# Will this change to a Trainium2 kernel pass its check?

The kernel runs 3 model parts in a row (mamba780, stable3, mt5d) on the 8 cores of one Trainium2 chip. It is written with Tile and Bass and kept as a source tree under src/, which a build step joins into one file. The check builds it, runs it in the instruction-level simulator with the race detector on, and compares the outputs with a reference. The source before the change passes.

## The change

~~~diff
--- a/src/mt5d/ffn.py
+++ b/src/mt5d/ffn.py
@@ -17,9 +17,9 @@
     nc.vector.tensor_tensor(out=g1[:], in0=ps[:, 2:, :], in1=roots, op=ALU.mult)
     d["hid"] = kit.sbuf("d.hid", [128, 2, T], BF16)
     nc.vector.scalar_tensor_tensor(out=d["hid"][:], in0=g3[:], scalar=0.5, in1=g1[:], op0=ALU.mult, op1=ALU.mult)
-def send_hidden(kit, d):
+def send_hidden(kit, d, *more):
     d["every"] = kit.sbuf("d.all", [128, 8, 2 * T], BF16)
-    gather(kit, (d["every"][:], d["hid"][:].rearrange("p i t -> p (i t)"), "R p c -> S p R c"))
+    gather(kit, (d["every"][:], d["hid"][:].rearrange("p i t -> p (i t)"), "R p c -> S p R c"), *more)
 def down(kit, d):
     every = d["every"]
     ps = kit.bank(1, "d_down", [T, OUT])
--- a/src/mt5d/memory.py
+++ b/src/mt5d/memory.py
@@ -21,7 +21,7 @@
 def values(kit, d, r):
     if r == 0:
         d["vm"] = kit.sbuf("d.vm", [128, RT, MINE], BF16)
-    ps = kit.bank((3, 6, 7)[r % 3], f"vm_ps{r}", [128, MINE])
+    ps = kit.bank(2 + r % 3, f"vm_ps{r}", [128, MINE])
     over_k(kit, ps[:], [d["memT"][:, k, 128 * r : 128 * r + 128] for k in range(KD)], [d["w_cv"][:, k, :] for k in range(KD)])
     (kit.nc.vector.tensor_copy if r % 2 else kit.nc.scalar.copy)(d["vm"][:, r, :], ps[:])
 
--- a/src/schedule.py
+++ b/src/schedule.py
@@ -63,13 +63,11 @@
     qkv.fresh(kit, s)
     attention(kit, s, d)
     memory.transposed(kit, d)
-    memory.keys(kit, d, 0)
-    warm_bank(kit, 4, 4)
+    warm_bank(kit, 4, 6)
     stable_out.output(kit, s, 0)
     gather(kit, stable_out.send_y(kit, s, 0))
-    memory.keys(kit, d, 1)
-    for r in range(5):
-        memory.values(kit, d, r)
+    for half in range(2):
+        memory.keys(kit, d, half)
 def attention(kit, s, d):
     for name in ("S", "G", "P", "pn", "dg"):
         s[name] = {}
@@ -119,8 +117,9 @@
     selfattn.softmax(kit, d)
     selfattn.mixed(kit, d)
     stream.send_heads(kit, d, "d.all")
-    stable_out.output(kit, s, 1)
-    warm_bank(kit, 2, 10)
+    for r in range(5):
+        memory.values(kit, d, r)
+    warm_bank(kit, 2, 8)
     kit.stream.hold(stream.add_heads(kit, d, d["w_o"]))
     mt5d_loads.outward(kit, d, "co")
     out.store(kit, y0[:, :1536])
@@ -132,8 +131,9 @@
     cross.queries(kit, d)
     warm_bank(kit, 3, 2)
     cross.attend(kit, d)
-    stream.send_heads(kit, d, "d.all2", stable_out.send_y(kit, s, 1))
-    warm_bank(kit, 2, 20)
+    stream.send_heads(kit, d, "d.all2")
+    stable_out.output(kit, s, 1)
+    warm_bank(kit, 2, 4)
     stream.add_heads(kit, d, d["w_co"])
     warm_bank(kit, 2, 4)
     stream.turned(kit, d, stream.copied(kit, d), "g_m")
@@ -142,7 +142,7 @@
     ffn.project(kit, d)
     stream.roots_row(kit, d)
     ffn.hidden(kit, d)
-    ffn.send_hidden(kit, d)
+    ffn.send_hidden(kit, d, stable_out.send_y(kit, s, 1))
     warm_bank(kit, 2, 20)
     ffn.down(kit, d)
     stable_out.store(kit, s, 1)
~~~

## Review

No result stands before this one. The change moves memory.keys, memory.values, stable_out.output and send_y, and puts the value banks at 2 to 4. What do the rest of attention and the following mt5d function call, and in which order?

~~~text
$ cat -n src/schedule.py | sed -n '80,155p'
80	    mt5d_loads.memory(kit, d)
81	    mt5d_loads.heads(kit, d, "ck", "cv")
82	    scores.softmax(kit, s, 0)
83	    warm_bank(kit, 0, 8)
84	    keys.units(kit, s, 36, 64)
85	    loads.values(kit, s, 0)
86	    values.spread(kit, s, 0)
87	    scores.scores(kit, s, 1)
88	    loads.values(kit, s, 2)
89	    for part in range(2):
90	        loads.out_weights(kit, s, part)
91	    keys.units(kit, s, 64, 68)
92	    scores.softmax(kit, s, 1)
93	    warm_bank(kit, 0, 8)
94	    keys.units(kit, s, 68, 82)
95	    values.spread(kit, s, 1)
96	    keys.units(kit, s, 82, 96)
97	    mt5d_loads.heads(kit, d, "q", "k", "v", "cq")
98	    scores.scores(kit, s, 2)
99	    scores.softmax(kit, s, 2)
100	    for block in range(2):
101	        values.summed(kit, s, block)
102	    values.spread(kit, s, 2)
103	    values.summed(kit, s, 2)
104	    stable_out.gather_mix(kit, s)
105	def mt5d(kit, s, d, y0):
106	    y1 = s["every0"][:].rearrange("p r c -> p (r c)")
107	    stream.turned(kit, d, y1, "g_a")
108	    kit.stream.hold(d["hT_done"])
109	    mt5d_loads.outward(kit, d, "o")
110	    mt5d_loads.hidden(kit, d)
111	    mt5d_loads.down(kit, d)
112	    stream.roots(kit, d, [y1[:, :384], y1[:, 384:]])
113	    warm_bank(kit, 4, 3)
114	    selfattn.project(kit, d)
115	    stream.roots_row(kit, d)
116	    stream.begin(kit, d, y1)
117	    selfattn.scores(kit, d)
118	    warm_bank(kit, 1, 10)
119	    selfattn.softmax(kit, d)
120	    selfattn.mixed(kit, d)
121	    stream.send_heads(kit, d, "d.all")
122	    stable_out.output(kit, s, 1)
123	    warm_bank(kit, 2, 10)
124	    kit.stream.hold(stream.add_heads(kit, d, d["w_o"]))
125	    mt5d_loads.outward(kit, d, "co")
126	    out.store(kit, y0[:, :1536])
127	    stable_out.store(kit, s, 0)
128	    warm_bank(kit, 2, 3)
129	    stream.turned(kit, d, stream.copied(kit, d), "g_c")
130	    stream.roots(kit, d, stream.halves(d))
131	    warm_bank(kit, 3, 3)
132	    cross.queries(kit, d)
133	    warm_bank(kit, 3, 2)
134	    cross.attend(kit, d)
135	    stream.send_heads(kit, d, "d.all2", stable_out.send_y(kit, s, 1))
136	    warm_bank(kit, 2, 20)
137	    stream.add_heads(kit, d, d["w_co"])
138	    warm_bank(kit, 2, 4)
139	    stream.turned(kit, d, stream.copied(kit, d), "g_m")
140	    stream.roots(kit, d, stream.halves(d))
141	    warm_bank(kit, 3, 3)
142	    ffn.project(kit, d)
143	    stream.roots_row(kit, d)
144	    ffn.hidden(kit, d)
145	    ffn.send_hidden(kit, d)
146	    warm_bank(kit, 2, 20)
147	    ffn.down(kit, d)
148	    stable_out.store(kit, s, 1)
149	    ffn.finish(kit, d)
150	def run(kit):
151	    m, s, d = {}, {"raw_k": {}, "raw_v": {}, "kT": {}, "ps": {}, "win": {}}, {"w_down": {}}
152	    with kit.tc.manual_schedule(engines=ORDERED):
153	        start(kit, m, s)
154	        y0 = kit.sbuf("s.y0", [128, 2560], BF16)
155	        mamba780(kit, m, s, d, y0[:, :1536])
~~~

Lines 105 to 149 show mt5d from the turn of y1 to ffn.finish: the values calls move behind send_heads at line 121 and output of half 1 behind the one at line 135. The schedule lines did not show the files' layout. Which files does src hold, so that the placement of buffers and banks can be found?

~~~text
$ wc -l src/*
    1 src/NAME
  206 src/build.py
   22 src/common/arena.py
   42 src/common/consts.py
    6 src/common/exchange.py
   15 src/common/kit.py
   18 src/common/matmul.py
   16 src/common/norms.py
    4 src/common/order.py
   17 src/common/plan.py
   17 src/common/pointwise.py
   22 src/common/section.py
    8 src/common/softmax.py
   23 src/common/stream.py
   12 src/common/types.py
   12 src/main.py
   18 src/mamba780/config.py
   49 src/mamba780/decay.py
   81 src/mamba780/intake.py
   22 src/mamba780/mix.py
   26 src/mamba780/out.py
   33 src/mamba780/plan.py
   31 src/mamba780/project.py
   12 src/mt5d/config.py
   48 src/mt5d/cross.py
   37 src/mt5d/ffn.py
   33 src/mt5d/loads.py
   26 src/mt5d/memory.py
   38 src/mt5d/plan.py
   48 src/mt5d/selfattn.py
   69 src/mt5d/stream.py
  157 src/schedule.py
   17 src/stable3/config.py
   35 src/stable3/keys.py
   27 src/stable3/loads.py
   53 src/stable3/norm.py
   21 src/stable3/out.py
   46 src/stable3/plan.py
   47 src/stable3/qkv.py
   53 src/stable3/scores.py
   40 src/stable3/values.py
 1508 total
~~~

The listing shows plan.py per section. Where does the mt5d plan put d.memT, d.vm and d.all, and what lies over them?

~~~text
$ cat -n src/mt5d/plan.py | sed -n '1,38p'
1	from src.common.plan import ACTS, KT0, KT1, KT2, V0, V1, V2, WIN
2	_A = ACTS + 23328
3	SBUF = {
4	    "d.mem": (KT0 + 20480, 7680),
5	    "d.memT": (KT1 + 20480, 7680),
6	    "d.w_ck": (KT0 + 28160, 2304),
7	    "d.w_cv": (KT0 + 30464, 2304),
8	    "d.kmT": (KT1 + 28160, 3840),
9	    "d.vm": (V2 + 15360, 1920),
10	    "d.w_q": (V2, 2304),
11	    "d.w_k": (V2 + 2304, 2304),
12	    "d.w_v": (V2 + 4608, 2304),
13	    "d.w_cq": (V2 + 6912, 2304),
14	    "d.w_gu": (V2 + 9216, 6144),
15	    "d.w_o": (KT2, 12288),
16	    "d.w_co": (KT2 + 12288, 12288),
17	    "d.w_down": (V0, 3072),
18	    "d.down": (V0 + 3072, 192),
19	    "d.downs": (V0 + 3264, 1536),
20	        "d.xn": (WIN + 3072, 1536),
21	    "d.hT": (WIN + 4608, 1152),
22	    "d.qT": (WIN + 5760, 576),
23	    "d.kT": (WIN + 6336, 576),
24	    "d.v": (WIN + 6912, 384),
25	    "d.s": (WIN + 7296, 1152),
26	    "d.p": (WIN + 8448, 3840),
27	    "d.pT": (WIN + 12288, 2880),
28	    "d.mixT": (WIN + 15168, 384),
29	    "d.hid": (WIN + 15552, 384),
30	    "d.y": (WIN + 15936, 1536),
31	    **{f"d.g{i}": (WIN + 17472 + 768 * i, 768) for i in range(4)},
32	    "d.junk": (WIN + 20544, 768),
33	    "d.R": (WIN + 21312, 384),
34	    "d.all": (ACTS, 3072),
35	    "d.all2": (ACTS + 3072, 3072),
36	    "d.small": (_A, 512),
37	    "d.gain_rows": (ACTS + 19936, 1536),
38	}
~~~

The same question holds for the other section whose tiles move in time: where does the stable3 plan put the tiles of output and send_y?

~~~text
$ cat -n src/stable3/plan.py | sed -n '1,46p'
1	from src.common.plan import ACTS, KT0, KT1, KT2, V0, V1, V2, WIN
2	PIECE = 5120
3	_A = ACTS + 6880
4	SBUF = {
5	    "s.kT0": (KT0, 32768),
6	    "s.kT1": (KT1, 32768),
7	    "s.kT2": (KT2, 32768),
8	    "s.w_q": (KT2, 12800),
9	    "s.w_k": (KT2 + 12800, 12800),
10	    "s.xn": (KT2 + 25600, 3072),
11	    "s.hT": (KT2 + 28672, 3840),
12	    **{f"s.k{i}": (V1 + PIECE * i, PIECE) for i in range(4)},
13	    **{f"s.k{4 + i}": (V0 + PIECE * i, PIECE) for i in range(4)},
14	    **{f"s.k{8 + i}": (V2 + PIECE * i, PIECE) for i in range(4)},
15	    "s.w_v": (V1, 12800),
16	    **{f"s.win{i}": (WIN + 4096 * i, 4096) for i in range(3)},
17	    "s.pm": (WIN + 12288, 4096),
18	    "s.qwin": (WIN + 16512, 7136),
19	    "s.pick": (KT2 + 25600, 3072),
20	    **{f"s.v{i}": (at, 4 * PIECE) for i, at in enumerate((V0, V1, KT1))},
21	    "s.w_next": (KT0, 6144),
22	    "s.w_rest": (KT0 + 6144, 14336),
23	    "s.all": (ACTS, 6144),
24	    "s.y0": (_A, 5120),
25	    "s.every1": (V2, 3584),
26	    "s.q": (_A + 5120, 640),
27	    "s.k": (_A + 5760, 640),
28	    "s.v": (_A + 6400, 640),
29	    "s.knT": (_A + 7040, 768),
30	    "s.vn": (_A + 7808, 480),
31	    "s.turn": (_A + 8288, 768),
32	    "s.raw": (_A + 9056, 512),
33	    "s.p": (_A + 9568, 1024),
34	    "s.diag0": (_A + 8288, 256),
35	    "s.diag1": (ACTS + 17472, 256),
36	    "s.diag2": (ACTS + 23840, 256),
37	    "s.o": (_A + 10848, 160),
38	    "s.mixT": (_A + 11008, 768),
39	    "s.res": (_A + 11776, 640),
40	    "s.y0_": (_A + 12416, 192),
41	    "s.y1_": (_A + 12608, 448),
42	    "s.every0": (_A + 13056, 1536),
43	    "s.rows": (_A + 14592, 1024),
44	    "s.turn_row": (_A + 15616, 64),
45	    "s.small": (_A + 15680, 768),
46	}
~~~

The moved output and send_y of half 1 need their own lines. Which tiles and banks do output, send_y and store use, and what do they read?

~~~text
$ cat -n src/stable3/out.py | sed -n '1,21p'
1	from src.common.exchange import gather
2	from src.common.matmul import over_k
3	from src.common.types import ALU, BF16
4	from src.stable3.config import NEXT, REST, B, E, H
5	def gather_mix(kit, s):
6	    s["all"] = kit.sbuf("s.all", [E, 8, H, B], BF16)
7	    gather(kit, (s["all"][:].rearrange("e r h b -> e r (h b)"), s["mixT"][:].rearrange("e h b -> e (h b)"), "R p c -> S p R c"))
8	def output(kit, s, part):
9	    name, width, at = (("w_next", NEXT, 0), ("w_rest", REST, NEXT))[part]
10	    every, w = s["all"], s[name]
11	    ps = kit.bank(2 + part, f"y1_ps{part}", [B, width])
12	    last = over_k(kit, ps[:], [every[:, k // H, k % H, :] for k in range(32)], [w[:, k, :] for k in range(32)])
13	    y = s[f"y{part}"] = kit.sbuf(f"s.y{part}_", [B, width], BF16)
14	    kit.nc.vector.tensor_tensor(out=y[:], in0=ps[:], in1=s["res"][:, at : at + width], op=ALU.add)
15	    return last
16	def send_y(kit, s, part):
17	    s[f"every{part}"] = kit.sbuf(f"s.every{part}", [B, 8, (NEXT, REST)[part]], BF16)
18	    return s[f"every{part}"][:], s[f"y{part}"][:], "R p c -> S p R c"
19	def store(kit, s, part):
20	    lo, width = ((0, NEXT), (8 * NEXT, REST))[part]
21	    kit.nc.sync.dma_start(out=kit.outs[1][:, lo : lo + 8 * width], in_=s[f"every{part}"][:].rearrange("p r c -> p (r c)"))
~~~

Some calls around the moved ones lie in mt5d/stream.py. What do send_heads, add_heads, turned and roots touch?

~~~text
$ cat -n src/mt5d/stream.py | sed -n '1,69p'
1	from src.common import norms
2	from src.common.exchange import gather
3	from src.common.matmul import over_k, transposes
4	from src.common.types import ALU, BF16, F32
5	from src.mt5d.config import EPS, KD, PAIRS, D, T
6	HALF = D // 2
7	def small(kit, name, width, at, dtype=F32):
8	    return kit.sbuf("d.small", [128, width], dtype, part=at)
9	def begin(kit, d, x):
10	    d["x"] = kit.bank(6, "d_stream", [T, 2, 512])[:, :, :HALF]
11	    for i in range(2):
12	        kit.nc.tensor.matmul(d["x"][:, i, :], lhsT=kit.consts.ident[:T, :T], rhs=x[:, HALF * i : HALF * i + HALF], start=True, stop=True)
13	def halves(d):
14	    return [d["x"][:, i, :] for i in range(2)]
15	def turned(kit, d, x, gain):
16	    nc = kit.nc
17	    d["hT"] = kit.sbuf("d.hT", [128, KD, T], BF16)
18	    flat = kit.bank(0, "d_x_t", [128, KD, 128], BF16)
19	    cols = x.rearrange("t (p k) -> t k p", k=KD)
20	    d["hT_done"] = transposes(kit, flat[:, :, :], [cols[:, k, :] for k in range(KD)], kit.consts.ident)
21	    for k0, k1 in ((0, 3), (3, KD)):
22	        scale = d[gain][:, k0:k1].unsqueeze(2).to_broadcast([128, k1 - k0, T])
23	        nc.vector.tensor_tensor(out=d["hT"][:, k0:k1, :], in0=flat[:, k0:k1, :T], in1=scale, op=ALU.mult)
24	def roots(kit, d, parts):
25	    ms, rs = small(kit, "ms", 2, 96)[:T, :], small(kit, "rs", 1, 128)[:T, :]
26	    junk = kit.sbuf("d.junk", [T, HALF], BF16)
27	    norms.mean_square_act(kit, parts, junk[:], [ms[:, 0:1], ms[:, 1:2]], D)
28	    norms.inverse_root(kit, rs, ms[:, 0:1], EPS, ms[:, 1:2])
29	    d["rs"] = rs
30	def roots_row(kit, d):
31	    ps = kit.bank(5, "d_roots", [128, T])
32	    d["R"] = kit.sbuf("d.R", [128, T], F32)
33	    kit.nc.tensor.matmul(ps[:], lhsT=d["rs"].to_broadcast([T, 128]), rhs=kit.consts.ident32[:T, :T], start=True, stop=True)
34	    kit.nc.scalar.copy(d["R"][:], ps[:])
35	def copied(kit, d):
36	    x = kit.sbuf("d.xn", [T, D], BF16)
37	    for i, part in enumerate(halves(d)):
38	        kit.nc.vector.tensor_copy(x[:, HALF * i : HALF * i + HALF], part)
39	    return x[:]
40	def head_rows(h):
41	    return slice(64 * (h % 2), 64 * (h % 2) + 64), h // 2
42	def across(kit, bank, w, right, width):
43	    ps = kit.bank(bank, f"across{bank}", [128, 2, width])
44	    for slot, (lo, n) in enumerate(((0, 128), (128, 64))):
45	        over_k(kit, ps[:n, slot, :], [w[:, k, lo : lo + n] for k in range(KD)], right)
46	    return ps
47	def split(kit, out, ps, scale=None):
48	    nc, width = kit.nc, ps.shape[2]
49	    if scale is None:
50	        nc.vector.tensor_copy(out[:, 0::2, :], ps[:64, :, :])
51	        nc.scalar.copy(out[:, 1, :], ps[64:, 0, :])
52	    else:
53	        nc.vector.tensor_tensor(out=out[:, 0::2, :], in0=ps[:64, :, :], in1=scale[:64, :].unsqueeze(1).to_broadcast([64, 2, width]), op=ALU.mult)
54	        nc.vector.tensor_tensor(out=out[:, 1, :], in0=ps[64:, 0, :], in1=scale[64:, :], op=ALU.mult)
55	def take(kit, d, out):
56	    d["mixT"] = kit.sbuf("d.mixT", [128, 2, T], BF16)
57	    kit.nc.gpsimd.memset(d["mixT"][64:, 1, :], 0.0)
58	    kit.nc.vector.tensor_copy(d["mixT"][:, 0, :], out[:, 0, :])
59	    kit.nc.scalar.copy(d["mixT"][:64, 1, :], out[:64, 1, :])
60	def send_heads(kit, d, place, *more):
61	    d["every"] = kit.sbuf(place, [128, 8, 2 * T], BF16)
62	    gather(kit, (d["every"][:], d["mixT"][:].rearrange("p s t -> p (s t)"), "R p c -> S p R c"), *more)
63	def add_heads(kit, d, w):
64	    every = d["every"]
65	    left = [every[:, 2 * i, :T] for i in range(PAIRS)] + [every[:64, 2 * i, T:] for i in range(PAIRS)]
66	    for half, out in enumerate(halves(d)):
67	        cols = slice(HALF * half, HALF * half + HALF)
68	        step = over_k(kit, out, left, [w[:, 0, i, cols] for i in range(PAIRS)] + [w[:64, 1, i, cols] for i in range(PAIRS)], first=False)
69	    return step
~~~

The stable3 plan puts s.all at ACTS with 6144 bytes, and the mt5d plan puts d.all at ACTS and d.all2 at ACTS + 3072 with 3072 bytes each; output reads s.all. Open hazards: that overlap, banks 2 to 4, d.memT and d.w_cv living longer, s.every1 over V2, and two sends in one gather. The schedule runs under manual_schedule(engines=ORDERED), so the issue order decides who can wait on whom. Which engines does ORDERED hold?

~~~text
$ cat -n src/common/types.py | sed -n '1,12p'
1	from concourse import bass, mybir
2	BF16 = mybir.dt.bfloat16
3	F32 = mybir.dt.float32
4	SIZE = {BF16: 2, F32: 4}
5	ACT = mybir.ActivationFunctionType
6	ALU = mybir.AluOpType
7	AXIS = mybir.AxisListType
8	_ENGINE = mybir.EngineType
9	ORDERED = {_ENGINE.PE, _ENGINE.Activation, _ENGINE.DVE, _ENGINE.SP, _ENGINE.Pool}
10	PSUM = bass.MemoryType.PSUM
11	ds = bass.ds
12	CORES = 8
~~~

The plans place tiles at fixed offsets, with s.all and d.all both at ACTS, and the matmuls of output at line 12 read s.all. When does the Tile library let a new tile take bytes of an older one, and which lines decide the release?

~~~text
$ grep -rnE 'release|overlap|offset=' docs
(library or docs, not printed)
~~~

types.py line 9 lists PE, Activation, DVE, SP and Pool as ordered; the grep pointed to docs/trainium-docs/programming-models/02-tile.md, lines 29 to 61, for tiles placed by offset. What does the first write of an overlapping tile wait for, reads issued before it or also later ones?

~~~text
$ cat -n docs/trainium-docs/programming-models/02-tile.md | sed -n '24,100p'
(library or docs, not printed)
~~~

The values calls now stand behind selfattn.mixed. Which banks and tiles does selfattn use?

~~~text
$ cat -n src/mt5d/selfattn.py | sed -n '1,48p'
1	from src.common import softmax as softmax_steps
2	from src.common.matmul import over_k, transposes
3	from src.common.types import ACT, ALU, AXIS, BF16, F32
4	from src.mt5d.config import H, KD, MINE, SCALE, E, T
5	from src.mt5d.stream import across, head_rows, small, split, take
6	def project(kit, d):
7	    nc = kit.nc
8	    right = [d["hT"][:, k, :] for k in range(KD)]
9	    q_ps = across(kit, 1, d["w_q"], right, T)
10	    d["qT"], d["kT"] = kit.sbuf("d.qT", [E, H, T], BF16), kit.sbuf("d.kT", [E, H, T], BF16)
11	    split(kit, d["qT"], q_ps)
12	    k_ps = across(kit, 2, d["w_k"], right, T)
13	    d["k_ps"] = k_ps
14	    v_ps = d["v_ps"] = kit.bank(3, "d_v", [T, MINE])
15	    over_k(kit, v_ps[:], right, [d["w_v"][:, k, :] for k in range(KD)])
16	def scores(kit, d):
17	    nc = kit.nc
18	    split(kit, d["kT"], d["k_ps"], d["R"])
19	    d["v"] = kit.sbuf("d.v", [T, MINE], BF16)
20	    nc.scalar.activation(out=d["v"][:], in_=d["v_ps"][:], func=ACT.Copy, scale=d["rs"])
21	    s_ps = d["s_ps"] = kit.bank(4, "d_s", [T, H, T])
22	    for h in range(H):
23	        nc.tensor.matmul(s_ps[:, h, :], lhsT=d["qT"][:, h, :], rhs=d["kT"][:, h, :], start=True, stop=True)
24	def softmax(kit, d):
25	    nc = kit.nc
26	    s = kit.sbuf("d.s", [T, H, T], F32)
27	    top, total = small(kit, "top", H, 160)[:T, :], small(kit, "total", H, 192)[:T, :]
28	    nc.vector.scalar_tensor_tensor(
29	        out=s[:], in0=d["s_ps"][:], scalar=d["rs"], in1=kit.consts.causal[:].unsqueeze(1).to_broadcast([T, H, T]), op0=ALU.mult, op1=ALU.add
30	    )
31	    softmax_steps.tops(kit, top, s[:])
32	    nc.vector.tensor_tensor(out=s[:], in0=s[:], in1=top.unsqueeze(2).to_broadcast([T, H, T]), op=ALU.subtract)
33	    nc.scalar.activation(out=s[:], in_=s[:], func=ACT.Exp, scale=SCALE)
34	    nc.vector.tensor_reduce(out=total, in_=s[:], axis=AXIS.X, op=ALU.add)
35	    nc.vector.reciprocal(total, total)
36	    d["p"] = kit.sbuf("d.p", [T, H, T], BF16)
37	    nc.vector.tensor_tensor(out=d["p"][:], in0=s[:], in1=total.unsqueeze(2).to_broadcast([T, H, T]), op=ALU.mult)
38	def mixed(kit, d):
39	    nc = kit.nc
40	    flat = kit.bank(5, "d_p_t", [T, H, T], BF16)
41	    transposes(kit, flat[:, :, :], [d["p"][:, h, :] for h in range(H)], kit.consts.ident)
42	    pT = kit.sbuf("d.pT", [T, H, T], BF16)
43	    nc.vector.tensor_copy(pT[:], flat[:])
44	    out = kit.bank(1, "d_mix", [128, 2, T])
45	    for h in range(H):
46	        rows, slot = head_rows(h)
47	        nc.tensor.matmul(out[rows, slot, :], lhsT=d["v"][:, E * h : E * h + E], rhs=pT[:, h, :], start=True, stop=True)
48	    take(kit, d, out)
~~~

The page 02-tile.md at line 48 says that a tile's first write waits for the last use of tiles written earlier on its bytes, so d.all waits for output(1), the last reader of s.all. Is the wait computed on later uses too while PE keeps the written order?

~~~text
$ cat -n docs/trainium-docs/programming-models/02-tile.md | sed -n '180,215p'
(library or docs, not printed)
~~~

out.py and stream.py compute through over_k. On which engine does over_k issue?

~~~text
$ cat -n src/common/matmul.py | sed -n '1,18p'
1	def over_k(kit, out, left, right, first=True, last=True):
2	    begun = None
3	    for k, (a, b) in enumerate(zip(left, right, strict=True)):
4	        step = kit.nc.tensor.matmul(out, lhsT=a, rhs=b, start=first and k == 0, stop=last and k == len(left) - 1, skip_group_check=not first)
5	        begun = begun or step
6	    return begun
7	def transposes(kit, out, blocks, ident):
8	    for i, block in enumerate(blocks):
9	        rows = block.shape[0]
10	        step = kit.nc.tensor.transpose(out[: block.shape[1], i, :rows], block, ident[:rows, :rows])
11	    return step
12	def warm(kit, out, times=1):
13	    m, a, b = out.shape
14	    for _ in range(times):
15	        rhs = kit.consts.ident[:, :b].unsqueeze(1).to_broadcast([128, a, b])
16	        kit.nc.tensor.matmul(out, lhsT=kit.consts.ident[:, :m], rhs=rhs, start=True, stop=True)
17	def warm_bank(kit, bank, times):
18	    warm(kit, kit.bank(bank, "heat", [128, 4, 128])[:], times)
~~~

matmul.py line 4 issues over_k on PE. Page 02-tile.md line 48 gives the wait for the bytes of a tile placed by offset, and line 205 says, for the engines that a manual_schedule region orders, that a waiting instruction delays all that the kernel wrote behind it on the same engine. Banks and the two-send gather stay partly open. Does the check stop on the s.all and d.all wait?

## Verdict

1. The change moves stable_out.output(kit, s, 1) from between send_heads("d.all") and add_heads(w_o) to behind send_heads("d.all2").
2. Its matmuls read s.all (out.py lines 10 and 12). s.all lies at ACTS, 6144 bytes; d.all takes ACTS to ACTS + 3072 and d.all2 the next 3072. Tile makes the first write of d.all wait for the last use of s.all, even one written later.
3. Before, PE issued output(1) ahead of add_heads, so s.all became free, the gather into d.all ran and add_heads followed.
4. Now PE, ordered by types.py line 9, must first issue add_heads(w_o), which reads d.all (stream.py lines 64 to 68). d.all waits for s.all, s.all waits for output(1), and output(1) stands behind add_heads on PE. The cycle closes. d.all2 also waits for s.all, but output(1) is written before add_heads(w_co), so that call adds no second cycle.
5. Values in banks 2 to 4: k_ps, v_ps and s_ps have their readers in selfattn.scores and softmax, written earlier, while d_stream holds banks 6 and 7, so banks add no cycle in these lines.
6. d.memT, d.w_cv and d.vm: no plan entry of mt5d or stable3 that is written after the move overlaps them. The mamba780 plan was not read.
7. s.every1 over V2 to V2 + 3584 covers d.w_q and part of d.w_k, both read before. The two-send gather of send_hidden was not followed into the library; it remains open, but the cycle comes first.

Forecast: deadlock.

## The check

~~~text
tile_stack_mamba780_stable3_mt5d.py: 39 modules, 1342 lines
E   concourse.bass_interp.DeadlockException: Deadlock detected!
E   Tile d_all_2398 (needed by I-2399, InstRemoteDMABroadcastHostgenTriggerAnt from src/common/exchange.py:3) is waiting for a slot of tag 'offset=188608 bytes=3072 bufs=1 align_bytes=32' of pool 'arena' (bufs=1); live tiles on the bytes of that tag's free slots: s_all_2142.
E   If tiles on the same bytes must be live at the same time, give one of them other bytes, for example with offset= or a larger ring window.
Core 0 deadlocked waiting for tile slot d_all_2398 (space=SB, bytes=393216, tag=Some("offset=188608 bytes=3072 bufs=1 align_bytes=32_arena_95")) in I-2399
(cores stuck: [0]; every core's waits and its program are in check.log)
1 failed
~~~

## Finding the cause

The output names tile d_all_2398, whose slot at 188608 is held by the live s_all_2142, as line 34 of src/mt5d/plan.py and line 23 of src/stable3/plan.py have it. Lines 4 to 37 of the mt5d plan place nothing at V1. Which tiles of other plans lie at V1?

~~~text
$ grep -rnE 'V1|"d\.all|ACTS' src
src/stable3/plan.py:1:from src.common.plan import ACTS, KT0, KT1, KT2, V0, V1, V2, WIN
src/stable3/plan.py:3:_A = ACTS + 6880
src/stable3/plan.py:12:    **{f"s.k{i}": (V1 + PIECE * i, PIECE) for i in range(4)},
src/stable3/plan.py:15:    "s.w_v": (V1, 12800),
src/stable3/plan.py:20:    **{f"s.v{i}": (at, 4 * PIECE) for i, at in enumerate((V0, V1, KT1))},
src/stable3/plan.py:23:    "s.all": (ACTS, 6144),
src/stable3/plan.py:35:    "s.diag1": (ACTS + 17472, 256),
src/stable3/plan.py:36:    "s.diag2": (ACTS + 23840, 256),
src/mamba780/plan.py:1:from src.common.plan import ACTS, KT0, KT1, V2
src/mamba780/plan.py:31:    "m.all": (ACTS, 6176),
src/mamba780/plan.py:32:    "m.small": (ACTS + 6176, 704),
src/schedule.py:119:    stream.send_heads(kit, d, "d.all")
src/schedule.py:134:    stream.send_heads(kit, d, "d.all2")
src/common/plan.py:2:WIN, V0, V1, V2, ACTS, END = 102400, 127168, 147648, 168128, 188608, 212800
src/mt5d/plan.py:1:from src.common.plan import ACTS, KT0, KT1, KT2, V0, V1, V2, WIN
src/mt5d/plan.py:2:_A = ACTS + 23328
src/mt5d/plan.py:34:    "d.all": (ACTS, 3072),
src/mt5d/plan.py:35:    "d.all2": (ACTS + 3072, 3072),
src/mt5d/plan.py:37:    "d.gain_rows": (ACTS + 19936, 1536),
src/mt5d/ffn.py:21:    d["every"] = kit.sbuf("d.all", [128, 8, 2 * T], BF16)
~~~

The stable3 tile s.v1 lies at V1 with 20480 bytes. At which lines does values.summed read s.v tiles, and do they stand before send_heads in the written order?

~~~text
$ cat -n src/stable3/values.py | sed -n '1,40p'
1	from src.common.section import close
2	from src.common.types import ALU, BF16, F32
3	from src.stable3.config import GROUPS, PER, STEPS, E, H
4	SIDES, LANES = 2, 4
5	def spread(kit, s, i):
6	    nc = kit.nc
7	    win = s["win"][i] = kit.sbuf(f"s.win{i}", [128, LANES, STEPS, 32], BF16)
8	    for quarter in range(4):
9	        wide = kit.bank(quarter % 2, f"spread_ps{i}{quarter}", [128, 4, 128])
10	        lo = 4 * quarter
11	        for j in range(4):
12	            weights = s["P"][i][:, lo + j, :, :].rearrange("p b c -> p (b c)")
13	            nc.tensor.matmul(wide[:, j, :], lhsT=weights, rhs=kit.consts.ident[:], start=True, stop=True)
14	        for q in range(SIDES):
15	            part = wide[:, :, 64 * q : 64 * q + 64].rearrange("p j (c n) -> p c j n", c=LANES)
16	            (nc.scalar.copy if quarter % 2 else nc.vector.tensor_copy)(win[:, :, lo : lo + 4, 16 * q : 16 * q + 16], part)
17	def summed(kit, s, i):
18	    nc, win, raw = kit.nc, s["win"][i], s["raw_v"][i]
19	    out = kit.bank(5, f"o_ps{i}", [128, SIDES, E])
20	    summed, done = kit.sections.count("summed"), {}
21	    with kit.sections.open("values", done):
22	        fresh = s["vn"][:, i, :].unsqueeze(1).to_broadcast([128, SIDES, E])
23	        nc.tensor.matmul(out[:], lhsT=s["dg"][i][:].rearrange("p c q b h -> p (c q b h)"), rhs=fresh, start=True, stop=False)
24	        for j in range(STEPS):
25	            for c in range(LANES):
26	                step = nc.tensor.matmul(
27	                    out[32 * c : 32 * c + 32, :, :], lhsT=win[:, c, j, :], rhs=raw[:, c:GROUPS:LANES, E * j : E * j + E], start=False, stop=j == STEPS - 1
28	                )
29	        summed.tick(step)
30	        close(done, (summed, [out, win, s["dg"][i], s["vn"], raw]))
31	    half, o = kit.sbuf("s.raw", [128, E], F32), kit.sbuf("s.o", [128, E], BF16)
32	    side = kit.consts.side
33	    nc.vector.tensor_scalar(out=half[:], in0=out[:, 0, :], scalar1=side[:, 0:1], scalar2=None, op0=ALU.mult)
34	    nc.vector.scalar_tensor_tensor(out=o[:], in0=out[:, 1, :], scalar=side[:, 1:2], in1=half[:], op0=ALU.mult, op1=ALU.add)
35	    flat = kit.bank(4, f"o_t{i}", [E, 1, 128], BF16)
36	    nc.tensor.transpose(flat[:, 0, :], o[:], kit.consts.ident[:])
37	    mine = s["mixT"][:, :, PER * i : PER * i + PER].rearrange("e h (q c b) -> e c q b h", q=SIDES, c=LANES)
38	    rows = flat[:, 0, :].rearrange("e (c q b h) -> e c q b h", c=LANES, q=SIDES, b=4)
39	    for q in range(SIDES):
40	        (nc.scalar.copy if q else nc.vector.tensor_copy)(mine[:, :, q], rows[:, :, q])
~~~

The plan of mamba780 was not read before the verdict. Which of its tiles lie on V1 and on the bytes up to ACTS + 6144?

~~~text
$ cat -n src/mamba780/plan.py | sed -n '1,33p'
1	from src.common.plan import ACTS, KT0, KT1, V2
2	_B = KT1 + 9216
3	SBUF = {
4	    "m.w_pg": (KT0, 6144),
5	    "m.w_val": (KT0 + 6144, 9216),
6	    "m.w_z": (KT0 + 15360, 9216),
7	    "m.diags": (KT0 + 24576, 5120),
8	    "m.tanh": (KT0 + 29696, 1536),
9	    "m.tanh2": (KT0 + 31232, 1536),
10	    "m.u2": (KT1, 1280),
11	    "m.gate2": (KT1 + 1280, 1536),
12	    "m.vdt": (KT1 + 2816, 768),
13	    "m.w_dt": (KT1 + 3584, 160),
14	    "m.taps": (KT1 + 3744, 1280),
15	    "m.u": (KT1 + 5024, 1312),
16	    "m.skips": (KT1 + 6336, 768),
17	    "m.g_rows": (KT1 + 7104, 256),
18	    "m.row": (KT1 + 7360, 32),
19	    "m.skip": (KT1 + 7392, 32),
20	    "m.x": (_B, 3072),
21	    "m.xn": (_B + 3072, 3072),
22	    "m.hT": (_B + 6144, 3072),
23	    "m.w_o": (V2, 9216),
24	    "m.fade": (V2 + 9216, 3072),
25	    "m.link": (V2 + 12288, 1536),
26	    "m.mix": (V2 + 13824, 1536),
27	    "m.sq": (V2 + 15360, 768),
28	    "m.pay": (V2 + 16128, 800),
29	    "m.y": (V2 + 16928, 384),
30	    "m.xres": (V2 + 17312, 384),
31	    "m.all": (ACTS, 6176),
32	    "m.small": (ACTS + 6176, 704),
33	}
~~~

The grep shows V1 used by s.k0 to s.k3, s.w_v and s.v1; values.summed lists raw at line 30, and schedule lines 101 and 103 of the old source call it before send_heads. The mamba780 plan has nothing at V1. Does the build order the program once d.all and d.all2 leave the bytes of s.all?

The message names tile d_all_2398 at offset 188608 (ACTS), 3072 bytes, wanted by the broadcast of exchange.py line 3, while s_all_2142 is live on those bytes. src/mt5d/plan.py line 34 puts d.all at ACTS and src/stable3/plan.py line 23 puts s.all there with 6144 bytes. The change moved stable_out.output(kit, s, 1), a reader of s.all at out.py lines 10 to 12, behind send_heads("d.all2"). On PE it now stands behind add_heads(w_o), which reads d.all. So d.all waits for the bytes of s.all, these wait for output(1), and output(1) waits on PE behind add_heads. Line 35 puts d.all2 at ACTS + 3072, also under s.all, and output(1) is written after its gather and before add_heads(w_co).

~~~diff
--- a/src/mt5d/plan.py
+++ b/src/mt5d/plan.py
@@ -31,8 +31,8 @@
     **{f"d.g{i}": (WIN + 17472 + 768 * i, 768) for i in range(4)},
     "d.junk": (WIN + 20544, 768),
     "d.R": (WIN + 21312, 384),
-    "d.all": (ACTS, 3072),
-    "d.all2": (ACTS + 3072, 3072),
+    "d.all": (V1, 3072),
+    "d.all2": (V1 + 3072, 3072),
     "d.small": (_A, 512),
     "d.gain_rows": (ACTS + 19936, 1536),
 }
~~~

The build likely orders the program, since s.v1 at V1 has its last readers before send_heads and s.all keeps its own bytes until output(1). The values banks and the two sends of send_hidden were not shown to be harmful, so the check likely passes with the moved calls kept.

~~~text
tile_stack_mamba780_stable3_mt5d.py: 39 modules, 1342 lines
Relative error of output 0 in the simulator: 3.911e-03
Relative error of output 1 in the simulator: 4.927e-03
Relative error of output 2 in the simulator: 7.617e-03
1 passed
~~~

## Why

The build stopped with a deadlock: d_all_2398, needed by a broadcast that the message places at src/common/exchange.py line 3, waited for bytes at offset 188608 while s_all_2142 was live there. The plans put s.all and d.all both at ACTS. The change wrote stable_out.output(kit, s, 1), whose matmuls read s.all, behind add_heads(w_o), whose matmuls read d.all, and PE is among the ordered engines. So d.all waited for output(1), which stood on PE behind add_heads(w_o), which needed d.all. With d.all and d.all2 at V1 and the moved calls kept, the check passed; the runs do not isolate the part of d.all2.

With d.all on the bytes of s.all, the build held while PE's last read of s.all was written before its first read of d.all and failed when it was written after; with separate bytes that later order held.

Read before the verdict: src/schedule.py:80-155, src/mt5d/plan.py:1-38, src/stable3/plan.py:1-46, src/stable3/out.py:1-21, src/mt5d/stream.py:1-69, src/common/types.py:1-12, docs/trainium-docs/programming-models/02-tile.md:24-100, src/mt5d/selfattn.py:1-48, docs/trainium-docs/programming-models/02-tile.md:180-215, src/common/matmul.py:1-18.
